# Will this change to a Trainium2 kernel pass its check?

The kernel runs 3 model parts in a row (fnetl, yuan, dsdec) on the 8 cores of one Trainium2 chip. It is written with Tile and Bass and kept as a source tree under src/, which a build step joins into one file. The check builds it, runs it in the instruction-level simulator with the race detector on, and compares the outputs with a reference. The source before the change passes.

## The change

~~~diff
--- a/src/common/arena.py
+++ b/src/common/arena.py
@@ -58,8 +58,8 @@
         width = self.plan.buffers[f"{name}.0"].shape[2]
         lo = 256 * b % width + m
         return self[f"{name}.{256 * b // width}"][:, k, lo : lo + 255 : 2]
-    def bank(self, shape, dtype=F32):
-        return self.banks.take(shape, dtype)
+    def bank(self, shape, dtype=F32, hold=False):
+        return self.banks.take(shape, dtype, hold)
 class Scratch:
     def __init__(self, small, work):
         self.small, self.work = small, work
--- a/src/common/banks.py
+++ b/src/common/banks.py
@@ -1,24 +1,21 @@
-from contextlib import contextmanager
 from src.common.base import F32, P
 BANK_BYTES = 2048
-SETS = {"all": tuple(range(8)), "chain": (0, 1, 2, 3, 4), "bulk": (5, 6, 7)}
+BANKS = 8
 class Banks:
     def __init__(self, pool):
-        self.pool, self.turn, self.now = pool, dict.fromkeys(SETS, 0), "all"
-    def use(self, name):
-        self.now = name
-    @contextmanager
-    def using(self, name):
-        before, self.now = self.now, name
-        yield
-        self.now = before
-    def take(self, shape, dtype=F32):
+        self.pool, self.turn, self.held = pool, 0, {}
+    def take(self, shape, dtype=F32, hold=False):
         n = 4 if dtype == F32 else 2
         for s in shape[1:]:
             n *= s
-        assert n <= BANK_BYTES and shape[0] <= P
-        banks = SETS[self.now]
-        bank = banks[self.turn[self.now] % len(banks)]
-        self.turn[self.now] += 1
-        return self.pool.tile(list(shape), dtype, name=f"bank{bank}", offset=BANK_BYTES * bank)
+        assert n <= BANK_BYTES and shape[0] <= P and len(self.held) < BANKS
+        while self.turn in self.held.values():
+            self.turn = (self.turn + 1) % BANKS
+        bank, self.turn = self.turn, (self.turn + 1) % BANKS
+        tile = self.pool.tile(list(shape), dtype, name=f"bank{bank}", offset=BANK_BYTES * bank)
+        if hold:
+            self.held[id(tile)] = bank
+        return tile
+    def release(self, tile):
+        del self.held[id(tile)]
 
--- a/src/common/norms.py
+++ b/src/common/norms.py
@@ -6,8 +6,8 @@
     if out.shape[-1] > 1:
         power = power.to_broadcast(list(out.shape))
     nc.gpsimd.tensor_tensor(out, out, power, ALU.pow)
-def spread(nc, a, pool, r, n):
-    bank = a.bank((P, n))
+def spread(nc, a, pool, r, n, hold=False):
+    bank = a.bank((P, n), hold=hold)
     for i in range(0, n, P):
         w = min(P, n - i)
         diag = pool.tile([w, w], F32, name=f"spread_{w}")
--- a/src/common/ordering.py
+++ b/src/common/ordering.py
@@ -1,10 +1,9 @@
 class Filler:
-    def __init__(self, pieces, banks):
-        self.pieces, self.banks = list(pieces), banks
+    def __init__(self, pieces):
+        self.pieces = list(pieces)
     def take(self, n):
-        with self.banks.using("bulk"):
-            for _ in range(min(n, len(self.pieces))):
-                self.pieces.pop(0)()
+        for _ in range(min(n, len(self.pieces))):
+            self.pieces.pop(0)()
     def rest(self):
         self.take(len(self.pieces))
 
--- a/src/dsdec/flow.py
+++ b/src/dsdec/flow.py
@@ -20,6 +20,7 @@
     attend.gather_queries(nc, a)
     newkey.rows(tc, a, pool)
     ymlp.scale(tc, a, "b", spread["b"], ymlp.SLOTS[8:])
+    a.banks.release(spread["b"])
     banks = []
     for lo in (0, 512):
         attend.scores(nc, a, banks, lo)
--- a/src/schedule.py
+++ b/src/schedule.py
@@ -46,8 +46,7 @@
         with traffic(run, windows, ytraffic.NAMES + dtraffic.NAMES):
             qkv.run(tc, a, run.pool)
             run.s.advance("y_qkv")
-            a.banks.use("chain")
-            cached, bulk = Filler(cache.pieces(tc, a), a.banks), yflow.bulk_pieces(run)
+            cached, bulk = Filler(cache.pieces(tc, a)), yflow.bulk_pieces(run)
             yflow.last_tokens(run, cached)
             ftraffic.store(run)
             dflow.attention(run, cached, bulk)
--- a/src/yuan/flow.py
+++ b/src/yuan/flow.py
@@ -7,7 +7,7 @@
     for j in range(6):
         pieces += [lambda j=j: mlp.gate_b(a, pool, pipe, held, j), lambda j=j: mlp.up_b(a, pipe, held, j)]
     pieces += [lambda r=r, c=c: mlp.down_b(a, pipe, r, c) for c in range(2) for r in range(8)]
-    return Filler(pieces, a.banks)
+    return Filler(pieces)
 def last_tokens(run, cached):
     tc, nc, a, s, pool, ex = run.tc, run.nc, run.a, run.s, run.pool, run.ex
     bulk = attend.Bulk(nc, a, pool)
--- a/src/yuan/mlp.py
+++ b/src/yuan/mlp.py
@@ -17,7 +17,7 @@
     compact = pool.tile([rows, cols], F32, name=f"y_rms{g}")
     rsqrt(nc, a, compact[:], total[:], 1.0 / D, EPS)
     meanwhile()
-    return spread(nc, a, pool, compact, n)
+    return spread(nc, a, pool, compact, n, hold=g == "b")
 def scale(tc, a, g, everywhere, slots):
     for r, m in slots:
         gain = column(a, "yuan_g_m", 2 * block_of(r) + m)
@@ -32,7 +32,7 @@
 def hidden_a(nc, a, pool, gate, up):
     silu_times(nc, pool, a["y_hid"][:, :, 256:], gate[:], up[:], "y_a")
 def gate_b(a, pool, pipe, held, j):
-    bank, half = a.bank((P, 256)), pool.tile([P, 256], F32, name="y_tanhb")
+    bank, half = a.bank((P, 256), hold=True), pool.tile([P, 256], F32, name="y_tanhb")
     held[j] = bank, half
     pipe.run(f"gate_b{j}", [Group(bank, bank[:], products(a, "y_wg", "b", j), tanh_of(half[:]))], [half])
 def up_b(a, pipe, held, j):
@@ -40,6 +40,7 @@
     bank = a.bank((P, 256))
     take = times(half[:], gate[:], a["y_hid"][:, j, :256])
     pipe.run(f"up_b{j}", [Group(bank, bank[:], products(a, "y_wu", "b", j), take)], [half, gate, a["y_hid"]])
+    a.banks.release(gate)
 def down_a(nc, a):
     bank = a.bank((P, KT, T - BULK))
     for o in range(KT):
~~~

## Review

The diff merges the bank sets chain and bulk into one rotation of eight PSUM banks and adds holds for two kinds of tile. Which lines of src/ take, hold, or release a bank, or call spread, using, or Filler?

~~~text
$ grep -rnE '\bbank\(|banks\b|spread\(|Filler|\.take\(|\.rest\(|using\(|Banks' src
src/schedule.py:7:from src.common.ordering import Filler
src/schedule.py:49:            a.banks.use("chain")
src/schedule.py:50:            cached, bulk = Filler(cache.pieces(tc, a), a.banks), yflow.bulk_pieces(run)
src/common/arena.py:44:    def __init__(self, plan, sbuf, banks):
src/common/arena.py:45:        self.plan, self.sbuf, self.banks, self.tiles = plan, sbuf, banks, {}
src/common/arena.py:61:    def bank(self, shape, dtype=F32):
src/common/arena.py:62:        return self.banks.take(shape, dtype)
src/common/banks.py:5:class Banks:
src/common/banks.py:11:    def using(self, name):
src/common/banks.py:20:        banks = SETS[self.now]
src/common/banks.py:21:        bank = banks[self.turn[self.now] % len(banks)]
src/common/rows.py:5:        bank = a.bank((n, 8, P), BF16)
src/common/consts.py:40:    bank = arena.bank((P, 2, 24), BF16)
src/common/run.py:3:from src.common.banks import Banks
src/common/run.py:10:        psum = stack.enter_context(tc.tile_pool(name="banks", bufs=1, space=bass.MemoryType.PSUM))
src/common/run.py:13:        self.a = Arena(plan, sbuf, Banks(psum))
src/common/pipeline.py:22:                    g.take(self, g.out)
src/common/norms.py:9:def spread(nc, a, pool, r, n):
src/common/norms.py:10:    bank = a.bank((P, n))
src/common/ordering.py:1:class Filler:
src/common/ordering.py:2:    def __init__(self, pieces, banks):
src/common/ordering.py:3:        self.pieces, self.banks = list(pieces), banks
src/common/ordering.py:5:        with self.banks.using("bulk"):
src/common/ordering.py:9:        self.take(len(self.pieces))
src/fnetl/mlp.py:7:    banks = [[a.bank((P, 4, ROWS)) for _ in range(2)] for _ in range(HT)]
src/fnetl/mlp.py:13:                chain(nc, banks[m][h][:], pairs, first=c == 0, last=c == CHUNKS - 1)
src/fnetl/mlp.py:17:            nc.scalar.activation(out, banks[m][h][:], ACT.Gelu_apprx_tanh, bias=column(a, "fnetl_b_m0up", m))
src/fnetl/mlp.py:23:            bank = a.bank((P, 4, ROWS))
src/fnetl/finish.py:7:    halves = [a.bank((P, 4, P)) for _ in range(2)]
src/fnetl/dft.py:8:        bank = a.bank((P, TT, ROWS), BF16)
src/fnetl/dft.py:13:    banks = [a.bank((P, n, 2 * ROWS)) for n in (3, 3, 2)]
src/fnetl/dft.py:17:            steps.append((banks[k // 3][:, k % 3, :], a.at("f_x", t)[:, k::DT], a["f_turned"][:, t, :], t == 0 and k % 3 == 0))
src/fnetl/dft.py:19:    for i, bank in enumerate(banks):
src/fnetl/dft.py:23:    halves = [a.bank((ROWS, 512)) for _ in range(2)]
src/fnetl/dft.py:40:    bank = a.bank((P, KC, ROWS), BF16)
src/dsdec/query.py:7:    bank = a.bank((P, KT, T))
src/dsdec/query.py:18:    bank = a.bank((P, 5, T))
src/dsdec/query.py:27:    turned = a.bank((ROT, HEADS, T))
src/dsdec/query.py:32:    latent = a.bank((P, CT, HEADS, T))
src/dsdec/output.py:9:    bank = a.bank((P, HEADS, T))
(105 lines in all)
~~~

The listing shows takers of banks in src/common, src/fnetl and src/dsdec but stops well before its 105 lines, so it is not complete. The hunk in src/dsdec/flow.py releases spread["b"]. Which code takes that tile, and what runs between its take, its release, and later bank takes there?

~~~text
$ cat -n src/dsdec/flow.py | sed -n '1,70p'
1	from src.common.softmax import normalized
2	from src.dsdec import attend, newkey, output, query
3	from src.dsdec import traffic as out
4	from src.dsdec.config import ROWS, SCALE
5	from src.yuan import finish as yfinish, mlp as ymlp
6	from src.yuan import traffic as yout
7	def attention(run, cached, bulk):
8	    tc, nc, a, s, pool, ex = run.tc, run.nc, run.a, run.s, run.pool, run.ex
9	    query.enter(tc, a, pool, lambda: None)
10	    s.advance("d_in")
11	    ex.wait("x2_b", "sums_b")
12	    spread = {}
13	    query.run(tc, a, lambda: spread.update(b=ymlp.rms(tc, a, pool, "b", lambda: None)))
14	    out.queries(run)
15	    ymlp.scale(tc, a, "b", spread["b"], ymlp.SLOTS[:8])
16	    cached.rest()
17	    s.advance("d_q")
18	    ex.wait("queries")
19	    s.gate("query", a["d_qrecv"][:], "d_q")
20	    attend.gather_queries(nc, a)
21	    newkey.rows(tc, a, pool)
22	    ymlp.scale(tc, a, "b", spread["b"], ymlp.SLOTS[8:])
23	    banks = []
24	    for lo in (0, 512):
25	        attend.scores(nc, a, banks, lo)
26	    newkey.columns(tc, a)
27	    attend.scores(nc, a, banks, 1024)
28	    s.advance("d_kv")
29	    normalized(nc, pool, banks, ROWS, SCALE)
30	    bulk.take(2)
31	    s.advance("d_attn")
32	    attend.context(nc, a)
33	    out.contexts(run)
34	    s.advance("d_ctx")
35	    bulk.take(2)
36	    ex.wait("contexts")
37	    output.mix(tc, a)
38	    out.x4(run)
39	    bulk.take(8)
40	    s.advance("d_mix")
41	    ex.wait("x4")
42	    s.gate("x4", a["parts_in"][:], "d_mix")
43	def mlp(run, bulk):
44	    tc, a, s = run.tc, run.a, run.s
45	    output.gate_up(tc, a, run.pool, lambda: (bulk.take(8), yout.bulk(run, 0)), lambda: bulk.take(2))
46	    s.advance("d_gu")
47	    output.down(run.nc, a)
48	    out.y2(run)
49	    bulk.rest()
50	    yout.bulk(run, 1)
51	    s.advance("d_down")
52	    yout.bulk_rows(run, 0, lambda: yfinish.tail(tc, a, run.outs[1]))
53	    output.final(tc, a, run.outs[2])
54	    yout.bulk_rows(run, 1)
~~~

The flow lines show spread["b"] made inside query.run at line 13 and bulk pieces taken inside output.gate_up at line 45; the diff adds the release after line 22. The hazards are an unheld bank taken again by bulk pieces before its last read, the bank of spread["b"] taken again by cached pieces before its last read, and score banks sharing a bank. Does a bank in src/dsdec/output.py stay live across those pieces?

~~~text
$ cat -n src/dsdec/output.py | sed -n '1,75p'
1	from src.common.base import ALU, P
2	from src.common.gates import silu_times
3	from src.common.pe import chain
4	from src.common.rows import to_rows
5	from src.dsdec.config import B, CT, HEADS, HID, KT, T
6	from src.dsdec.normed import rms_columns
7	def mix(tc, a):
8	    nc = tc.nc
9	    bank = a.bank((P, HEADS, T))
10	    ctx = a["d_ctxall"][:].rearrange("p r (c b) h -> p r c b h", b=B)
11	    for h in range(HEADS):
12	        out = bank[:, h, :].rearrange("p (r b) -> p r b", b=B)
13	        chain(nc, out, ((a["d_wuv"][:, c, h, :], ctx[:, :, c, :, h]) for c in range(CT)))
14	    nc.vector.tensor_copy(a["d_mix"][:], bank[:])
15	    part = a.bank((P, KT, T))
16	    for o in range(KT):
17	        chain(nc, part[:, o, :], ((a.block("d_wo", h, o // 2, o % 2), a["d_mix"][:, h, :]) for h in range(HEADS)))
18	    nc.vector.tensor_copy(a["d_opart"][:], part[:])
19	def gate_up(tc, a, pool, first, second):
20	    nc = tc.nc
21	    bank = a.bank((P, KT, T))
22	    pairs = [(a["ident"][:], a["d_x"][:])] + [(a["ident"][:], a["parts_in"][:, r, :, :]) for r in range(8)]
23	    chain(nc, bank[:], pairs)
24	    nc.vector.tensor_copy(a["d_x4"][:], bank[:])
25	    rms_columns(nc, a, pool, a["d_x4"][:], a["d_h4"][:], "dsdec_g_m", first)
26	    gate, up = [a.bank((P, 6, T)) for _ in range(2)]
27	    for bank, w in ((gate, "d_wg"), (up, "d_wu")):
28	        for j in range(6):
29	            chain(nc, bank[:, j, :], ((a.at(w, k)[:, HID[j] : HID[j] + P], a["d_h4"][:, k, :]) for k in range(KT)))
30	    silu_times(nc, pool, a["d_hid"][:], gate[:], up[:], "d_a")
31	    second()
32	def down(nc, a):
33	    bank = a.bank((P, KT, T))
34	    for o in range(KT):
35	        chain(nc, bank[:, o, :], ((a.block("d_wd", j, o // 2, o % 2), a["d_hid"][:, j, :]) for j in range(6)))
36	    nc.vector.tensor_copy(a["d_part"][:], bank[:])
37	def final(tc, a, out):
38	    nc = tc.nc
39	    bank = a.bank((P, KT, T))
40	    chain(nc, bank[:], ((a["ident"][:], a["d_pall"][:, r, :, :]) for r in range(8)))
41	    nc.vector.tensor_tensor(a["d_yT"][:], bank[:], a["d_x4"][:], ALU.add)
42	    to_rows(nc, a, a["d_yT"], a["d_y"], T, (nc.vector.tensor_copy, nc.scalar.copy))
43	    nc.sync.dma_start(out=out[:, :], in_=a["d_y"][:])
~~~

The flow lines call ymlp.rms and ymlp.scale, and the diff's hunk of src/yuan/flow.py makes bulk pieces of gate_b, up_b and down_b; all of these are in src/yuan/mlp.py, where holds were added. When is each gate bank held and released relative to its last reader, and what does the hold protect?

~~~text
$ cat -n src/yuan/mlp.py | sed -n '1,75p'
1	from src.common.base import ALU, F32, P, block_of
2	from src.common.consts import EPS, column
3	from src.common.gates import silu_times, tanh_of, times
4	from src.common.norms import rsqrt, spread
5	from src.common.pe import chain
6	from src.common.pipeline import Group, copy_to
7	from src.yuan.config import BULK, BULK_CUT, D, GROUPS, HID, KT, T
8	H2 = {"a": "y_h2a", "b": "y_xallb"}
9	SLOTS = [(r, m) for r in range(8) for m in range(2)]
10	def rms(tc, a, pool, g, meanwhile):
11	    nc = tc.nc
12	    n = GROUPS[g][1]
13	    rows, cols = min(n, P), (n + P - 1) // P
14	    total = a.bank((rows, cols))
15	    for i in range(cols):
16	        chain(nc, total[:, i : i + 1], [(a[f"y_stall{g}"][:, P * i : P * i + rows], a["onesf"][:8, 0:1])])
17	    compact = pool.tile([rows, cols], F32, name=f"y_rms{g}")
18	    rsqrt(nc, a, compact[:], total[:], 1.0 / D, EPS)
19	    meanwhile()
20	    return spread(nc, a, pool, compact, n)
21	def scale(tc, a, g, everywhere, slots):
22	    for r, m in slots:
23	        gain = column(a, "yuan_g_m", 2 * block_of(r) + m)
24	        tc.nc.vector.scalar_tensor_tensor(a[H2[g]][:, r, m, :], a[f"y_xall{g}"][:, r, m, :], gain, everywhere[:], ALU.mult, ALU.mult)
25	def products(a, w, g, j):
26	    return [(a.at(w, 2 * block_of(r) + m)[:, HID[j] : HID[j] + P], a[H2[g]][:, r, m, :]) for r, m in SLOTS]
27	def half_a(nc, a, w):
28	    bank = a.bank((P, 6, 64))
29	    for j in range(6):
30	        chain(nc, bank[:, j, :], products(a, w, "a", j))
31	    return bank
32	def hidden_a(nc, a, pool, gate, up):
33	    silu_times(nc, pool, a["y_hid"][:, :, 256:], gate[:], up[:], "y_a")
34	def gate_b(a, pool, pipe, held, j):
35	    bank, half = a.bank((P, 256)), pool.tile([P, 256], F32, name="y_tanhb")
36	    held[j] = bank, half
37	    pipe.run(f"gate_b{j}", [Group(bank, bank[:], products(a, "y_wg", "b", j), tanh_of(half[:]))], [half])
38	def up_b(a, pipe, held, j):
39	    gate, half = held.pop(j)
40	    bank = a.bank((P, 256))
41	    take = times(half[:], gate[:], a["y_hid"][:, j, :256])
42	    pipe.run(f"up_b{j}", [Group(bank, bank[:], products(a, "y_wu", "b", j), take)], [half, gate, a["y_hid"]])
43	def down_a(nc, a):
44	    bank = a.bank((P, KT, T - BULK))
45	    for o in range(KT):
46	        chain(nc, bank[:, o, :], ((a.block("y_wd", j, o // 2, o % 2), a["y_hid"][:, j, BULK:]) for j in range(6)))
47	    nc.vector.tensor_copy(a["y_pa"][:], bank[:])
48	def down_b(a, pipe, r, c):
49	    lo, hi = BULK_CUT[c : c + 2]
50	    part, b = a[f"y_partb{c}"], block_of(r)
51	    groups = []
52	    for m in range(2):
53	        bank = a.bank((P, hi - lo))
54	        pairs = [(a.block("y_wd", j, b, m), a["y_hid"][:, j, lo:hi]) for j in range(6)]
55	        groups.append(Group(bank, bank[:], pairs, copy_to(part[:, r, m, :], m == 0)))
56	    pipe.run(f"down_b{c}_{r}", groups, [part])
~~~

No bank in src/dsdec/output.py spans first or second: line 24 copies before first, line 30 consumes gate and up before second. In src/yuan/mlp.py up_b hands take to pipe.run, so the release may precede the actual read. When does src/common/pipeline.py issue the products and take?

~~~text
$ cat -n src/common/pipeline.py | sed -n '1,70p'
1	class Group:
2	    def __init__(self, bank, out, pairs, take=None, first=True, last=True):
3	        self.bank, self.out, self.pairs, self.take, self.first, self.last = bank, out, list(pairs), take, first, last
4	class Pipeline:
5	    def __init__(self, tc):
6	        self.tc, self.nc = tc, tc.nc
7	        self.filled = tc.alloc_semaphore("pipe_filled")
8	        self.acted = tc.alloc_semaphore("pipe_acted")
9	        self.moved = tc.alloc_semaphore("pipe_moved")
10	    def run(self, name, groups, written=()):
11	        self.counts = {"pe": 0, "act": 0, "dve": 0}
12	        done, inputs = {}, {}
13	        with self.tc.tile_critical(name=name, done=done):
14	            for g in groups:
15	                for k, (lhsT, rhs) in enumerate(g.pairs):
16	                    start, stop = g.first and k == 0, g.last and k == len(g.pairs) - 1
17	                    inst = self.nc.tensor.matmul(g.out, lhsT=lhsT, rhs=rhs, start=start, stop=stop)
18	                    inputs.update({ap.tensor.name: ap.tensor for ap in (lhsT, rhs)})
19	                inst.then_inc(self.filled, 1)
20	                self.counts["pe"] += 1
21	                if g.take:
22	                    g.take(self, g.out)
23	            ends = [(self.filled, "pe"), (self.acted, "act"), (self.moved, "dve")]
24	            ends = [(sem, self.counts[e]) for sem, e in ends if self.counts[e]]
25	            done[ends[0]] = [t[:] for t in inputs.values()]
26	            for key in ends:
27	                done[key] = done.get(key, []) + [t[:] for t in [g.bank for g in groups] + list(written)]
28	    def act(self, trace):
29	        self.nc.scalar.wait_ge(self.filled, self.counts["pe"])
30	        trace(self.nc.scalar).then_inc(self.acted, 1)
31	        self.counts["act"] += 1
32	    def dve(self, trace, moved=None):
33	        self.nc.vector.wait_ge(self.filled, self.counts["pe"])
34	        if moved is not None:
35	            self.nc.vector.wait_ge(self.moved, moved)
36	        trace(self.nc.vector).then_inc(self.moved, 1)
37	        self.counts["dve"] += 1
38	def copy_to(dst, on_act):
39	    def take(pipe, out):
40	        if on_act:
41	            pipe.act(lambda e: e.copy(dst, out))
42	        else:
43	            pipe.dve(lambda e: e.tensor_copy(dst, out))
44	    return take
~~~

The up_b release in the diff is keyed by id(tile), and rms returns whatever spread returns. Does spread in src/common/norms.py return the taken bank itself, and does rsqrt or the loop take further banks before spread is read?

~~~text
$ cat -n src/common/norms.py | sed -n '1,40p'
1	from src.common.base import ACT, ALU, BF16, F32, P
2	from src.common.pe import chain
3	def rsqrt(nc, a, out, value, scale, eps):
4	    nc.vector.tensor_scalar(out, value, scale, eps, ALU.mult, ALU.add)
5	    power = a["power"][: out.shape[0], :]
6	    if out.shape[-1] > 1:
7	        power = power.to_broadcast(list(out.shape))
8	    nc.gpsimd.tensor_tensor(out, out, power, ALU.pow)
9	def spread(nc, a, pool, r, n):
10	    bank = a.bank((P, n))
11	    for i in range(0, n, P):
12	        w = min(P, n - i)
13	        diag = pool.tile([w, w], F32, name=f"spread_{w}")
14	        nc.vector.tensor_scalar(diag[:], a["ident"][:w, :w], r[:w, i // P : i // P + 1], None, ALU.mult)
15	        chain(nc, bank[:, i : i + w], [(a["onesf"][:w, :], diag[:])])
16	    return bank
17	def layer_stats(nc, a, pool, halves, rows, eps):
18	    raw = pool.tile([rows, 6 * len(halves)], F32, name="ln_raw")
19	    for i, half in enumerate(halves):
20	        nc.vector.bn_stats(raw[:, 6 * i : 6 * i + 6], half)
21	    agg = pool.tile([rows, 2], F32, name="ln_agg")
22	    nc.vector.bn_aggr(agg[:], raw[:])
23	    rstd = pool.tile([rows, 1], F32, name="ln_rstd")
24	    rsqrt(nc, a, rstd[:], agg[:, 1:2], 1.0, eps)
25	    return agg[:, 0:1], rstd[:]
26	def rms_rows(nc, a, pool, row, rows, width, eps):
27	    junk = pool.tile([rows, width], BF16, name="rms_junk")
28	    total = pool.tile([rows, 1], F32, name="rms_total")
29	    nc.scalar.activation(junk[:], row, ACT.Square, accum_out=total[:])
30	    rstd = pool.tile([rows, 1], F32, name="rms_rstd")
31	    rsqrt(nc, a, rstd[:], total[:], 1.0 / width, eps)
32	    return rstd[:]
~~~

Banks are tiles of the pool made at src/common/run.py line 10 with bufs=1, each with an explicit offset. How are that pool and the other pools set?

~~~text
$ cat -n src/common/run.py | sed -n '1,50p'
1	from concourse import bass
2	from src.common.arena import Arena, Scratch
3	from src.common.banks import Banks
4	from src.common.pipeline import Pipeline
5	from src.common.stream import Stream
6	class Run:
7	    def __init__(self, tc, plan, stack, outs):
8	        self.tc, self.nc, self.outs, self.ex = tc, tc.nc, outs, None
9	        sbuf = stack.enter_context(tc.tile_pool(name="arena", bufs=1))
10	        psum = stack.enter_context(tc.tile_pool(name="banks", bufs=1, space=bass.MemoryType.PSUM))
11	        small = stack.enter_context(tc.tile_pool(name="small", bufs=2))
12	        work = stack.enter_context(tc.tile_pool(name="work", bufs=1))
13	        self.a = Arena(plan, sbuf, Banks(psum))
14	        self.pool = Scratch(small, work)
15	        self.s = Stream(tc, self.a)
16	        self.pipe = Pipeline(tc)
~~~

spread returns the taken bank itself (norms.py line 16), so the id matches; run.py shows bufs=1 but not the ordering of two tiles at the same offset. In pipeline.py, lines 13-27, run issues products and take before up_b releases. In src/yuan/flow.py, which bank stays live across cached or bulk pieces?

~~~text
$ cat -n src/yuan/flow.py | sed -n '1,60p'
1	from src.common.ordering import Filler
2	from src.yuan import attend, mlp, oproj
3	from src.yuan import traffic as out
4	def bulk_pieces(run):
5	    a, pool, pipe, held = run.a, run.pool, run.pipe, {}
6	    pieces = []
7	    for j in range(6):
8	        pieces += [lambda j=j: mlp.gate_b(a, pool, pipe, held, j), lambda j=j: mlp.up_b(a, pipe, held, j)]
9	    pieces += [lambda r=r, c=c: mlp.down_b(a, pipe, r, c) for c in range(2) for r in range(8)]
10	    return Filler(pieces, a.banks)
11	def last_tokens(run, cached):
12	    tc, nc, a, s, pool, ex = run.tc, run.nc, run.a, run.s, run.pool, run.ex
13	    bulk = attend.Bulk(nc, a, pool)
14	    bank = attend.last_scores(nc, a)
15	    bulk.scores(0)
16	    attend.last_mix(nc, a, attend.last_weights(nc, a, pool, bank))
17	    out.mix(run, "a")
18	    for i in range(2):
19	        bulk.weights(i)
20	    bulk.mix(0)
21	    s.advance("y_attn")
22	    ex.wait("mix_a")
23	    oproj.residual(nc, a, "a", oproj.products(nc, a, "a"))
24	    out.x2(run, "a")
25	    for i in range(2, 4):
26	        bulk.weights(i)
27	    bulk.mix(1)
28	    out.mix(run, "b")
29	    s.advance("y_o")
30	    ex.wait("x2_a", "sums_a")
31	    mlp.scale(tc, a, "a", mlp.rms(tc, a, pool, "a", lambda: None), mlp.SLOTS)
32	    gate = mlp.half_a(nc, a, "y_wg")
33	    ex.wait("mix_b")
34	    s.gate("x2", a["y_mallb"][:], "y_o")
35	    bank = oproj.products(nc, a, "b")
36	    up = mlp.half_a(nc, a, "y_wu")
37	    oproj.residual(nc, a, "b", bank)
38	    mlp.hidden_a(nc, a, pool, gate, up)
39	    s.advance("y_gu")
40	    mlp.down_a(nc, a)
41	    out.x3(run)
42	    out.x2(run, "b")
43	    cached.take(5)
44	    s.advance("y_down")
45	    ex.wait("x3")
46	    s.gate("x3", a["parts_in"][:], "y_down")
~~~

last_tokens shows cached.take(5) at line 43 with no local bank read after it, while dsdec/flow.py line 16 runs the rest later. The open question, from those two lines: in src/dsdec, which pieces, callbacks and helper functions take a bank or carry one between pieces?

~~~text
$ grep -rnE 'a\.bank\(|rms_columns\(|meanwhile|pieces|held|spread\(|partial|lambda|yield|def (pieces|scores|context|columns|rows|run|piece|turn)' src/dsdec
src/dsdec/query.py:5:def enter(tc, a, pool, meanwhile):
src/dsdec/query.py:7:    bank = a.bank((P, KT, T))
src/dsdec/query.py:15:    rms_columns(nc, a, pool, a["d_x"][:], a["d_h"][:], "dsdec_g_a", meanwhile)
src/dsdec/query.py:16:def run(tc, a, meanwhile):
src/dsdec/query.py:18:    bank = a.bank((P, 5, T))
src/dsdec/query.py:26:    meanwhile()
src/dsdec/query.py:27:    turned = a.bank((ROT, HEADS, T))
src/dsdec/query.py:32:    latent = a.bank((P, CT, HEADS, T))
src/dsdec/traffic.py:6:def contexts(run):
src/dsdec/traffic.py:7:    flat = lambda name: run.a[name][:].rearrange("p s k h -> p s (k h)")
src/dsdec/traffic.py:12:    run.ex.to_first("y2", run.a["d_pall"][:], lambda r: run.a["d_pall"][:, r], run.a["d_part"][:])
src/dsdec/output.py:9:    bank = a.bank((P, HEADS, T))
src/dsdec/output.py:15:    part = a.bank((P, KT, T))
src/dsdec/output.py:21:    bank = a.bank((P, KT, T))
src/dsdec/output.py:25:    rms_columns(nc, a, pool, a["d_x4"][:], a["d_h4"][:], "dsdec_g_m", first)
src/dsdec/output.py:26:    gate, up = [a.bank((P, 6, T)) for _ in range(2)]
src/dsdec/output.py:33:    bank = a.bank((P, KT, T))
src/dsdec/output.py:39:    bank = a.bank((P, KT, T))
src/dsdec/flow.py:9:    query.enter(tc, a, pool, lambda: None)
src/dsdec/flow.py:13:    query.run(tc, a, lambda: spread.update(b=ymlp.rms(tc, a, pool, "b", lambda: None)))
src/dsdec/flow.py:45:    output.gate_up(tc, a, run.pool, lambda: (bulk.take(8), yout.bulk(run, 0)), lambda: bulk.take(2))
src/dsdec/flow.py:52:    yout.bulk_rows(run, 0, lambda: yfinish.tail(tc, a, run.outs[1]))
src/dsdec/tables.py:21:    bank = a.bank((P, 2), BF16)
src/dsdec/newkey.py:6:def rows(tc, a, pool):
src/dsdec/newkey.py:8:    bank = a.bank((B, 8, KVC), BF16)
src/dsdec/newkey.py:20:def columns(tc, a):
src/dsdec/newkey.py:22:    bank = a.bank((P, CT + 1, 4), BF16)
src/dsdec/newkey.py:28:    key = a.bank((ROT, B))
src/dsdec/plan.py:66:    s.add(f"d_lat.{b}", (ins["dsdec_lat_past"][b].rearrange("(t p) c -> p t c", p=P), lambda x: x[:, 0]))
src/dsdec/plan.py:68:    s.add("d_rotn", *[(ins["dsdec_rot_past"][b].rearrange("(t p) c -> p t c", p=P), lambda x, b=b: x[:, b]) for b in range(B)])
src/dsdec/plan.py:76:    s.add("d_wkv", (w, lambda t: t[:, : KT * KVC].rearrange("p (b x) -> p b x", b=8)), clear=lambda t: t[:, KT * KVC :])
src/dsdec/normed.py:6:def rms_columns(nc, a, pool, x, out, gain, meanwhile):
src/dsdec/normed.py:8:    total = a.bank((T, 1))
src/dsdec/normed.py:15:    meanwhile()
src/dsdec/normed.py:16:    everywhere = spread(nc, a, pool, r, T)
src/dsdec/cache.py:6:    bank = a.bank((P, ST, P), BF16)
src/dsdec/cache.py:13:    bank = a.bank((ROT, ST, P), BF16)
src/dsdec/cache.py:19:    bank = a.bank((P, HEADS, CT, P), BF16)
src/dsdec/cache.py:24:def pieces(tc, a):
src/dsdec/cache.py:25:    out = [lambda: up_keys(tc, a)] + [lambda b=b, c=c: latents(tc, a, b, c) for b in range(B) for c in range(CT)]
(48 lines in all)
~~~

cache.py takes one bank per function at lines 6, 13 and 19; normed.py takes total at line 8 and calls meanwhile at line 15, where gate_up puts bulk.take(8). Are these banks consumed before a later piece or callback takes more?

~~~text
$ grep -rnE '^def (up_keys|latents|rms_columns|pieces|scores|context|normalized)|total|bank\[:|bank\[|meanwhile\(\)|banks\.append|return out|banks\b.*(in|\[)|rsqrt\(nc|rms\(tc' src/dsdec
src/dsdec/query.py:11:        steps.append((bank[:, 2 * b : 2 * b + 2, :], a["ident"][:], a["y_xalla"][:, r, :, 40:], r == 0))
src/dsdec/query.py:12:    steps += [(bank[:], a["ident"][:], a["parts_in"][:, r, :, :], False) for r in range(8)]
src/dsdec/query.py:14:    nc.vector.tensor_copy(a["d_x"][:], bank[:])
src/dsdec/query.py:20:        chain(nc, bank[:, i, :], ((a.at("d_wq", k)[:, lo : lo + P], a["d_h"][:, k, :]) for k in range(KT)))
src/dsdec/query.py:21:    chain(nc, bank[:, 4, :], ((a["d_wkv"][:, KVC * k : KVC * k + P], a["d_h"][:, k, :]) for k in range(KT)))
src/dsdec/query.py:22:    nc.vector.tensor_copy(a["d_qn"][:], bank[:, 0:3:2, :])
src/dsdec/query.py:24:        nc.scalar.copy(a["d_qr"][ROT * h : ROT * (h + 1), :], bank[ROT * h : ROT * (h + 1), 1 + 2 * h, :])
src/dsdec/query.py:25:    nc.vector.tensor_copy(a["d_qsend"][:KVC, :, QCOLS:], bank[:KVC, 4, :].rearrange("p (s b) -> p s b", b=B))
src/dsdec/query.py:26:    meanwhile()
src/dsdec/traffic.py:6:def contexts(run):
src/dsdec/output.py:12:        out = bank[:, h, :].rearrange("p (r b) -> p r b", b=B)
src/dsdec/output.py:14:    nc.vector.tensor_copy(a["d_mix"][:], bank[:])
src/dsdec/output.py:23:    chain(nc, bank[:], pairs)
src/dsdec/output.py:24:    nc.vector.tensor_copy(a["d_x4"][:], bank[:])
src/dsdec/output.py:29:            chain(nc, bank[:, j, :], ((a.at(w, k)[:, HID[j] : HID[j] + P], a["d_h4"][:, k, :]) for k in range(KT)))
src/dsdec/output.py:35:        chain(nc, bank[:, o, :], ((a.block("d_wd", j, o // 2, o % 2), a["d_hid"][:, j, :]) for j in range(6)))
src/dsdec/output.py:36:    nc.vector.tensor_copy(a["d_part"][:], bank[:])
src/dsdec/output.py:40:    chain(nc, bank[:], ((a["ident"][:], a["d_pall"][:, r, :, :]) for r in range(8)))
src/dsdec/output.py:41:    nc.vector.tensor_tensor(a["d_yT"][:], bank[:], a["d_x4"][:], ALU.add)
src/dsdec/flow.py:13:    query.run(tc, a, lambda: spread.update(b=ymlp.rms(tc, a, pool, "b", lambda: None)))
src/dsdec/flow.py:23:    banks = []
src/dsdec/tables.py:22:    flip(nc, bank[:], a["d_rope_rows"][:].rearrange("j i r -> j (i r)"), a["ident"][:2, :2])
src/dsdec/tables.py:23:    nc.vector.tensor_copy(vec[:], bank[:])
src/dsdec/newkey.py:10:        flip(nc, bank[:, r, :], a["d_qrecv"][:KVC, r, QCOLS:], a["ident"][:KVC, :KVC])
src/dsdec/newkey.py:12:    nc.vector.tensor_copy(raw[:], bank[:].rearrange("b r c -> b (r c)"))
src/dsdec/newkey.py:15:    total = pool.tile([B, 1], F32, name="d_newsum")
src/dsdec/newkey.py:16:    nc.scalar.activation(junk[:], raw[:, :C], ACT.Square, accum_out=total[:])
src/dsdec/newkey.py:18:    rsqrt(nc, a, rstd[:], total[:], 1.0 / C, EPS)
src/dsdec/newkey.py:24:        flip(nc, bank[:, c, :B], a["d_new"][:B, c::CT], a["ident"][:B, :B])
src/dsdec/newkey.py:25:    flip(nc, bank[:ROT, CT, :B], a["d_krrow"][:], a["ident"][:B, :B])
src/dsdec/newkey.py:26:    nc.vector.tensor_copy(a["d_newT"][:], bank[:, :CT, :B])
src/dsdec/newkey.py:27:    nc.vector.tensor_copy(a["d_krraw"][:], bank[:ROT, CT, :B])
src/dsdec/plan.py:65:def latents(s, ins, b):
src/dsdec/normed.py:6:def rms_columns(nc, a, pool, x, out, gain, meanwhile):
src/dsdec/normed.py:8:    total = a.bank((T, 1))
src/dsdec/normed.py:9:    chain(nc, total[:], ((a["d_sq"][:, k, :], a["ones"][:, 0:1]) for k in range(KT)))
src/dsdec/normed.py:14:    rsqrt(nc, a, r[:], total[:], 1.0 / D, EPS)
src/dsdec/normed.py:15:    meanwhile()
src/dsdec/cache.py:4:def latents(tc, a, b, c):
src/dsdec/cache.py:8:        flip(nc, bank[:, t, :], a.at("d_lat", b)[:, t, c::CT], a["ident"][:])
(54 lines in all)
~~~

Lines 14 and 22-25 show normed.py's total and query.py's bank read before meanwhile; cache.py's consumers and normalized were not shown. From the diff's removed use and using, and its hold for b: where does src/ still use them, call rms, or run the pipeline before the bulk pieces?

~~~text
$ grep -rnE 'banks\.use|banks\.using|Filler\(|\brms\(|pipe\.run\(|tile_critical|\.release\(|cached\.|bulk\.(take|rest)\(|a\.banks|\.now\b|SETS' src
src/schedule.py:49:            a.banks.use("chain")
src/schedule.py:50:            cached, bulk = Filler(cache.pieces(tc, a), a.banks), yflow.bulk_pieces(run)
src/common/banks.py:4:SETS = {"all": tuple(range(8)), "chain": (0, 1, 2, 3, 4), "bulk": (5, 6, 7)}
src/common/banks.py:7:        self.pool, self.turn, self.now = pool, dict.fromkeys(SETS, 0), "all"
src/common/banks.py:9:        self.now = name
src/common/banks.py:12:        before, self.now = self.now, name
src/common/banks.py:14:        self.now = before
src/common/banks.py:20:        banks = SETS[self.now]
src/common/banks.py:21:        bank = banks[self.turn[self.now] % len(banks)]
src/common/banks.py:22:        self.turn[self.now] += 1
src/common/stream.py:19:        self.now = -1 if stage is None else self.arena.plan.stages[stage]
src/common/stream.py:23:            elif self.arena.plan.free_after(self.queue[0].name) <= self.now:
src/common/stream.py:38:        with self.tc.tile_critical(name=f"load_{self.issued}", done={(sem, 16 * len(load.pieces)): [tile]}):
src/common/pipeline.py:13:        with self.tc.tile_critical(name=name, done=done):
src/common/ordering.py:5:        with self.banks.using("bulk"):
src/fnetl/mlp.py:27:    pipe.run(f"f_down{c}", groups, [part])
src/dsdec/flow.py:13:    query.run(tc, a, lambda: spread.update(b=ymlp.rms(tc, a, pool, "b", lambda: None)))
src/dsdec/flow.py:16:    cached.rest()
src/dsdec/flow.py:30:    bulk.take(2)
src/dsdec/flow.py:35:    bulk.take(2)
src/dsdec/flow.py:39:    bulk.take(8)
src/dsdec/flow.py:45:    output.gate_up(tc, a, run.pool, lambda: (bulk.take(8), yout.bulk(run, 0)), lambda: bulk.take(2))
src/dsdec/flow.py:49:    bulk.rest()
src/yuan/flow.py:10:    return Filler(pieces, a.banks)
src/yuan/flow.py:31:    mlp.scale(tc, a, "a", mlp.rms(tc, a, pool, "a", lambda: None), mlp.SLOTS)
src/yuan/flow.py:43:    cached.take(5)
src/yuan/mlp.py:10:def rms(tc, a, pool, g, meanwhile):
src/yuan/mlp.py:37:    pipe.run(f"gate_b{j}", [Group(bank, bank[:], products(a, "y_wg", "b", j), tanh_of(half[:]))], [half])
src/yuan/mlp.py:42:    pipe.run(f"up_b{j}", [Group(bank, bank[:], products(a, "y_wu", "b", j), take)], [half, gate, a["y_hid"]])
src/yuan/mlp.py:56:    pipe.run(f"down_b{c}_{r}", groups, [part])
~~~

The grep shows no call of Filler, use or using that the diff leaves as it was, rms for b called once (dsdec/flow.py line 13), and pipe.run with a fnetl caller. It did not show cache.py's consumers. Since cached.take(5) and cached.rest split its pieces, does any piece leave a bank unread for a later one?

~~~text
$ cat -n src/dsdec/cache.py | sed -n '1,30p'
1	from src.common.base import BF16, P
2	from src.common.pe import flip
3	from src.dsdec.config import B, CT, HEADS, ROT, ST
4	def latents(tc, a, b, c):
5	    nc = tc.nc
6	    bank = a.bank((P, ST, P), BF16)
7	    for t in range(ST):
8	        flip(nc, bank[:, t, :], a.at("d_lat", b)[:, t, c::CT], a["ident"][:])
9	    out = a.at("d_latT", b)[:, c, :].rearrange("p (t s) -> p t s", t=ST)
10	    (nc.vector.tensor_copy if c % 2 and b else nc.scalar.copy)(out, bank[:])
11	def ropes(tc, a, b):
12	    nc = tc.nc
13	    bank = a.bank((ROT, ST, P), BF16)
14	    for t in range(ST):
15	        flip(nc, bank[:, t, :], a["d_rotn"][:, b, t, :], a["ident"][:])
16	    nc.vector.tensor_copy(a["d_rotT"][:, b, :].rearrange("p (t s) -> p t s", t=ST), bank[:])
17	def up_keys(tc, a):
18	    nc = tc.nc
19	    bank = a.bank((P, HEADS, CT, P), BF16)
20	    for h in range(HEADS):
21	        for c in range(CT):
22	            flip(nc, bank[:, h, c, :], a["d_wuk"][:, c, h, :], a["ident"][:])
23	    nc.scalar.copy(a["d_wukT"][:].rearrange("p h (c e) -> p h c e", c=CT), bank[:])
24	def pieces(tc, a):
25	    out = [lambda: up_keys(tc, a)] + [lambda b=b, c=c: latents(tc, a, b, c) for b in range(B) for c in range(CT)]
26	    return out + [lambda b=b: ropes(tc, a, b) for b in range(B)]
~~~

The last lines show that each function in cache.py copies its bank out before it returns, so a split of the pieces leaves no unread bank. The scores and normalized code, the yuan attend code and Tile's ordering of bank reuse were not read. Does the changed kernel pass?

## Verdict

1. The change replaces the chain banks 0-4 and bulk banks 5-7 with one rotation of eight that skips held banks. The split used to keep filler pieces off chain banks; now they may take any bank that is not held.
2. spread["b"] is the carried tile: taken at src/dsdec/flow.py:13, read at 15 and 22, with cached.rest at 16 between. The hold skips its bank and the release follows line 22. norms.py:16 returns the bank itself, so the id matches; the one call of rms for b is line 13.
3. The gate bank is held from gate_b to up_b; bulk.take at flow.py:30, 35, 39 and 45 takes even counts, so the pairs stay together. The release follows pipe.run, which issues the DVE read, and up_b lists gate under its ends (pipeline.py:23-27).
4. Other banks near fillers: cache.py copies out at 10, 16 and 23; normed.py:14 reads total before meanwhile; output.py:24 and 30 read before first and second; query.py:22-25 read before line 26.
5. Callers: the grep shows no use or using outside the changed lines.
6. Open: attend.scores, normalized and yuan attend were not read; no filler stands between their takes in the flows, and seven or eight free banks replace five, so a clash is unlikely. Tile's ordering of reuse at bufs=1 was not read either. fnetl/mlp.py:27 runs the pipeline too, before bulk, likely on mixed banks. Weighed as open, this leaves a pass most likely.

Forecast: passes.

## The check

~~~text
tile_stack_fnetl_yuan_dsdec.py: 48 modules, 1653 lines
Relative error of output 0 in the simulator: 3.906e-03
Relative error of output 1 in the simulator: 7.314e-03
Relative error of output 2 in the simulator: 7.977e-03
1 passed
~~~

## What the pass rests on

The changed kernel passes, and the hold on spread["b"] appears to be what its safety rests on most. Without it, the takes between its take and its last read at src/dsdec/flow.py line 22 decide. What are B and CT in src/dsdec/config.py, which give the number of cached pieces?

~~~text
$ grep -rnE '\bB\b|\bCT\b|\bST\b' src/dsdec/config.py
4:B = 3
6:ST = S // 128
8:CT = C // 128
17:QCOLS = CT * HEADS * B + HEADS * B
18:SEND = QCOLS + B
~~~

B is 3 and CT is C // 128; C was not among those lines, so the piece count stays in terms of CT: 1 + 3 * CT + 3 by cache.py lines 25-26. Which lines of the Tile library treat a tile read after a later tile took its slot?

~~~text
$ grep -rnE 'waiting for tile slot|potentially conflicting|def tile\(|offset: |released|waiting to start' lib/concourse
(library or docs, not printed)
~~~

The value of C was not printed by the config lines, and cache.py lines 25-26 need it through CT for the number of takes that follow cached.take(5). What does src/dsdec/config.py set C to?

~~~text
$ grep -rnE '\bC\b.*=|^(KVC|ROT|HEADS|S|T)\b' src/dsdec/config.py
1:T = 24
5:S = 1024
7:C = 512
9:ROT = 64
10:HEADS = 2
16:KVC = (C + ROT) // 8
~~~

C is 512, so CT is 4 and cache.py gives 1 + 3 * 4 + 3 = 16 pieces. The library lines pointed to lib/concourse/tile_rust.pyi line 111 for the pool's tile and line 128 for its offset. What do they say of a tile read after its slot was taken again?

~~~text
$ cat -n lib/concourse/tile_rust.pyi | sed -n '66,144p'
(library or docs, not printed)
~~~

The stub at lines 111 to 129 only lists offset among the arguments of tile and does not say what happens on reuse. What do the pages in docs/ say of tiles that share an offset or a slot, and of a read after the slot is taken again?

~~~text
$ grep -rnE 'offset=|same offset|tile slot|slot.*(release|wait)|deadlock|(overlap|share).*(tile|bytes)' docs
(library or docs, not printed)
~~~

The docs page docs/trainium-docs/programming-models/02-tile.md, line 48, says that tiles placed by offset may lie on common bytes, and that the first write to such a tile is held back until whatever tiles were written there before it have been used for the last time. How does the check end when spread["b"] is no longer held?

The hold on spread["b"] keeps its bank out of the rotation until dsdec/flow.py line 22 has read it. Without it the rotation returns after eight takes. Between its take and line 22 stand turned and latent (query.py lines 27 and 32, 2), the remaining cached pieces (16 - 5 = 11) and newkey.rows (1), so at least 14. A cached piece thus takes the bank before the second scale is traced. Its first write should wait for a reader that is itself behind it in order, so the build likely stops in Tile's scheduler with a deadlock on a tile slot.

~~~diff
--- a/src/dsdec/flow.py
+++ b/src/dsdec/flow.py
@@ -20,7 +20,6 @@
     attend.gather_queries(nc, a)
     newkey.rows(tc, a, pool)
     ymlp.scale(tc, a, "b", spread["b"], ymlp.SLOTS[8:])
-    a.banks.release(spread["b"])
     banks = []
     for lo in (0, 512):
         attend.scores(nc, a, banks, lo)
--- a/src/yuan/mlp.py
+++ b/src/yuan/mlp.py
@@ -17,7 +17,7 @@
     compact = pool.tile([rows, cols], F32, name=f"y_rms{g}")
     rsqrt(nc, a, compact[:], total[:], 1.0 / D, EPS)
     meanwhile()
-    return spread(nc, a, pool, compact, n, hold=g == "b")
+    return spread(nc, a, pool, compact, n)
 def scale(tc, a, g, everywhere, slots):
     for r, m in slots:
         gain = column(a, "yuan_g_m", 2 * block_of(r) + m)
~~~

The check should fail at the build with a Tile scheduler deadlock: a cached piece's bank would wait for the release of spread["b"], whose last reader at dsdec/flow.py line 22 stands behind it.

~~~text
tile_stack_fnetl_yuan_dsdec.py: 48 modules, 1652 lines
E   concourse.bass_interp.DeadlockException: Deadlock detected!
E   Tile bank6_2168 (needed by I-2169, InstMatmult from src/common/pe.py:9) is waiting for a slot of tag 'offset=12288 bytes=2048 bufs=1 align_bytes=32' of pool 'banks' (bufs=1); all of that tag's slots are held by bank6_2086.
E   If the tiles on a line above must be live at the same time, raise bufs= for their tag or give some of them another tag.
E   If tiles on the same bytes must be live at the same time, give one of them other bytes, for example with offset= or a larger ring window.
Core 0 deadlocked waiting for tile slot bank6_2168 (space=PSUM, bytes=262144, tag=Some("offset=12288 bytes=2048 bufs=1 align_bytes=32_banks_98")) in I-2169
(cores stuck: [0]; every core's waits and its program are in check.log)
1 failed
~~~

## Why

In src/common/banks.py, one rotation of eight PSUM banks skips held ones, so the cached pieces run at src/dsdec/flow.py line 16 stay off the bank of spread["b"], which is released only after its last read at line 22. This passed; with that hold and release removed, the build stopped in Tile's scheduler, bank6_2168 waiting for the slot held by bank6_2086. By the order of takes the two are likely a cached piece's bank and spread["b"]; the message does not name them so. The runs do not isolate the hold in gate_b.

Here the check passed where the cached pieces kept off the bank of spread["b"] until its last read, by separate bank sets before the change and by the hold after it; the build failed where the rotation returned to it before that read.

Read before the verdict: src/dsdec/flow.py:1-70, src/dsdec/output.py:1-75, src/yuan/mlp.py:1-75, src/common/pipeline.py:1-70, src/common/norms.py:1-40, src/common/run.py:1-50, src/yuan/flow.py:1-60, src/dsdec/cache.py:1-30.
